# Will this change to a Trainium2 kernel pass its check?

The kernel runs 3 model parts in a row (gptneo, yuan, nllbd) on the 8 cores of one Trainium2 chip. It is written with Tile and Bass and kept as a source tree under src/, which a build step joins into one file. The check builds it, runs it in the instruction-level simulator with the race detector on, and compares the outputs with a reference. The source before the change passes.

## The change

~~~diff
--- a/src/schedule.py
+++ b/src/schedule.py
@@ -49,18 +49,23 @@
             turned.append(keys.turn_chunk(k, c, landed[c], free))
         warm.run(k, WARM_BANK, 48)
         tiles, root = y_norm.run(k)
-        qk, v, projected = project.run(k, tiles, root)
+        q = rope.rotated(k, 0, project.scaled(k, "q", project.product(k, "q", tiles), root))
         turned.append(keys.turn_chunk(k, AHEAD, landed[AHEAD], free))
-        qt, new = rope.run(k, qk)
-        k.pool.wait(projected)
-        memory.clear(k)
+        qt = rope.turned(k, q)
+        key = rope.rotated(k, 2, project.scaled(k, "k", project.product(k, "k", tiles), root))
+        new = rope.new_scores(k, key)
         emptied, kept = [], []
         for c in range(CHUNKS):
             if len(turned) < CHUNKS:
                 turned.append(keys.turn_chunk(k, len(turned), landed[len(turned)], free))
             scored = scores.chunk(k, c, turned[c][0], qt, emptied, kept)
         landed = [y_loads.cache(k, "v", c, (turned[c][1],)) for c in range(CHUNKS)]
-        normed, diag = soften.rows(k, kept[-1], new)
+        s = soften.folded(k, kept[-1])
+        projected = project.product(k, "v", tiles, emptied)
+        normed, diag = soften.rows(k, s, new)
+        v = project.scaled(k, "v", projected, root)
+        k.pool.wait(projected)
+        memory.clear(k)
         weights = soften.columns(k, normed)
         values.begin(k, v, diag)
         for c in range(CHUNKS):
@@ -68,7 +73,7 @@
             if c % values.HALF == values.HALF - 1:
                 values.finish(k, c // values.HALF, mixed)
         y_loads.out_weights(k, mixed)
-        n_loads.memory(k, (projected, scored, kept[-1]))
+        n_loads.memory(k, (projected, s))
         warm.run(k, WARM_BANK, 44)
     x.gather(k.arena.peek("mix")[:], k.arena.peek("y_mt")[:].rearrange("e h t -> e (h t)"))
     with k.stage("yuan_out"):
--- a/src/yuan/config.py
+++ b/src/yuan/config.py
@@ -10,7 +10,7 @@
 SCALE = 0.088388348
 KEY_BANKS = (0, 1, 2, 3)
 TURN_BANKS = (6, 7)
-QK_BANK, V_BANK, Q_BANK = 4, 5, 6
+PROJECT_BANKS, Q_BANK = {"q": 4, "k": 6, "v": 5}, 7
 SCORE_BANKS = (4, 5)
 FOLD_BANK, BACK_BANKS = 6, (7, 4)
 MIX_BANKS = (0, 1)
--- a/src/yuan/plan.py
+++ b/src/yuan/plan.py
@@ -10,7 +10,7 @@
     arena.plan("work", 0, ("y_h", [128, 16, 128], BF), ("y_qk", [128, 4, 2, 64], F32), ("y_t1", [128, 4, 2, 64], F32), ("y_t2", [128, 4, 2, 64], F32),
                ("y_rot", [128, 4, 2, 64], BF), ("y_qt", [128, 128, 2], BF), ("y_dg", [128, 2, 128], BF), ("y_pe", [128, RUN, 2, SPAN], F32),
                ("y_mt", [128, 2, 128], BF), ("y_vnew", [128, 2, 128], BF), ("y_ys", [128, 256], BF))
-    arena.plan("work", 0, ("y_high", [128, RUN, GROUPS, PACK], BF), ("y_low", [128, RUN, GROUPS, PACK], BF))
+    arena.plan("near", 4 * KB, ("y_high", [128, RUN, GROUPS, PACK], BF), ("y_low", [128, RUN, GROUPS, PACK], BF))
     arena.plan("near", 0, ("y_own0", [128, BLOCKS, PACK, 2], F32), ("y_own1", [128, BLOCKS, PACK, 2], F32), ("y_sum", [128, BLOCKS, PACK], F32))
     arena.plan("work", 6 * KB, ("y_sq1", [128, 1024], BF), ("y_sq2", [128, 1024], BF))
     arena.plan("fixed", 7 * KB - 64, ("y_stat", [128, 16], F32))
--- a/src/yuan/project.py
+++ b/src/yuan/project.py
@@ -1,18 +1,17 @@
-from src.common.kinds import FN, OP
-from src.yuan.config import QK_BANK, TILES, V_BANK
-def run(k, tiles, root):
-    nc, pe, act, dve = k.nc, k.pe, k.act, k.dve
-    h, w = k.sb("y_h"), [k.sb("y_w" + n) for n in "qkv"]
-    out = [k.bank(QK_BANK)[:, 0:256], k.bank(QK_BANK)[:, 256:512], k.bank(V_BANK)[:, 0:256]]
+from src.common.kinds import FN
+from src.yuan.config import PROJECT_BANKS, TILES
+def product(k, name, tiles, after=()):
+    out = k.bank(PROJECT_BANKS[name])[:, 0:256]
+    k.pe.wait(*after)
     for t in range(TILES):
-        pe.wait(tiles[t])
-        for i in range(3):
-            m = nc.tensor.matmul(out=out[i], lhsT=h[:, t, :], rhs=w[i][:, t, :], start=t == 0 and i != 1, stop=t == TILES - 1, skip_group_check=True)
-    done, r = pe.mark(m), k.sb("y_stat")[:, 2:3]
-    k.ends(done, "y_wq", "y_wk", "y_wv")
-    act.wait(done, root)
-    qk = act.mark(nc.scalar.activation(out=k.sb("y_qk")[:].rearrange("p a b c -> p (a b c)"), in_=k.bank(QK_BANK), func=FN.Copy, scale=r))
-    dve.wait(done, root)
-    v = dve.mark(nc.vector.tensor_scalar(out=k.sb("y_vnew")[:].rearrange("p a b -> p (a b)"), in0=out[2], scalar1=r, scalar2=None, op0=OP.mult))
-    return qk, v, done
+        k.pe.wait(tiles[t])
+        m = k.nc.tensor.matmul(out=out, lhsT=k.sb("y_h")[:, t, :], rhs=k.sb("y_w" + name)[:, t, :], start=t == 0, stop=t == TILES - 1)
+    p = k.pe.mark(m)
+    k.ends(p, "y_w" + name)
+    return p
+def scaled(k, name, ready, root):
+    dest = {"q": k.sb("y_qk")[:, 0:2], "k": k.sb("y_qk")[:, 2:4], "v": k.sb("y_vnew")}[name]
+    dest = dest[:].rearrange("p a b -> p (a b)") if name == "v" else dest.rearrange("p a b c -> p (a b c)")
+    k.act.wait(ready, root)
+    return k.act.mark(k.nc.scalar.activation(out=dest, in_=k.bank(PROJECT_BANKS[name])[:, 0:256], func=FN.Copy, scale=k.sb("y_stat")[:, 2:3]))
 
--- a/src/yuan/rope.py
+++ b/src/yuan/rope.py
@@ -1,24 +1,28 @@
 from src.common import turn
 from src.common.kinds import OP
 from src.yuan.config import Q_BANK, SCALE
-def run(k, ready):
-    nc, dve = k.nc, k.dve
-    qk, t1, t2, rot, stat, angle = (k.sb(n) for n in ("y_qk", "y_t1", "y_t2", "y_rot", "y_stat", "turn"))
-    cos, sin = (angle[:, a:a + 64].unsqueeze(1).unsqueeze(1).broadcast_to([128, 4, 2, 64]) for a in (0, 64))
+def rotated(k, at, ready):
+    nc, dve, heads = k.nc, k.dve, slice(at, at + 2)
+    x, t1, t2, rot, angle = (k.sb(n) for n in ("y_qk", "y_t1", "y_t2", "y_rot", "turn"))
+    cos, sin = (angle[:, a:a + 64].unsqueeze(1).unsqueeze(1).broadcast_to([128, 2, 2, 64]) for a in (0, 64))
     dve.wait(ready)
-    dve.mark(nc.vector.tensor_tensor(out=t1[:], in0=qk[:], in1=cos, op=OP.mult))
-    dve.wait(dve.mark(nc.vector.tensor_tensor(out=t2[:], in0=qk[:], in1=sin, op=OP.mult)))
-    dve.mark(nc.vector.tensor_tensor(out=rot[:, :, 0, :], in0=t1[:, :, 0, :], in1=t2[:, :, 1, :], op=OP.subtract))
-    turned = dve.mark(nc.vector.tensor_tensor(out=rot[:, :, 1, :], in0=t1[:, :, 1, :], in1=t2[:, :, 0, :], op=OP.add))
-    k.pe.wait(turned)
-    q = turn.blocks(k, Q_BANK, [rot[:, i].rearrange("p a b -> p (a b)") for i in range(2)])
-    dve.wait(q)
-    pq = k.half(Q_BANK)[:, 0:256].rearrange("e (h t) -> e h t", h=2)
-    qt = dve.mark(nc.vector.tensor_copy(out=k.sb("y_qt")[:].rearrange("e t h -> e h t"), in_=pq))
+    dve.mark(nc.vector.tensor_tensor(out=t1[:, heads], in0=x[:, heads], in1=cos, op=OP.mult))
+    dve.wait(dve.mark(nc.vector.tensor_tensor(out=t2[:, heads], in0=x[:, heads], in1=sin, op=OP.mult)))
+    dve.mark(nc.vector.tensor_tensor(out=rot[:, heads, 0, :], in0=t1[:, heads, 0, :], in1=t2[:, heads, 1, :], op=OP.subtract))
+    return dve.mark(nc.vector.tensor_tensor(out=rot[:, heads, 1, :], in0=t1[:, heads, 1, :], in1=t2[:, heads, 0, :], op=OP.add))
+def turned(k, ready):
+    rot = k.sb("y_rot")
+    k.pe.wait(ready)
+    k.dve.wait(turn.blocks(k, Q_BANK, [rot[:, i].rearrange("p a b -> p (a b)") for i in range(2)]))
+    source = k.half(Q_BANK)[:, 0:256].rearrange("e (h t) -> e h t", h=2)
+    return k.dve.mark(k.nc.vector.tensor_copy(out=k.sb("y_qt")[:].rearrange("e t h -> e h t"), in_=source))
+def new_scores(k, ready):
+    nc, dve, rot, stat = k.nc, k.dve, k.sb("y_rot"), k.sb("y_stat")
+    dve.wait(ready)
     for i in range(2):
-        new = dve.mark(nc.vector.scalar_tensor_tensor(
-            out=t1[:, 0:1].rearrange("p a b c -> p (a b c)"), in0=rot[:, i].rearrange("p a b -> p (a b)"), scalar=-SCALE,
+        p = dve.mark(nc.vector.scalar_tensor_tensor(
+            out=k.sb("y_t1")[:, 0:1].rearrange("p a b c -> p (a b c)"), in0=rot[:, i].rearrange("p a b -> p (a b)"), scalar=-SCALE,
             in1=rot[:, 2 + i].rearrange("p a b -> p (a b)"), op0=OP.mult, op1=OP.mult, accum_out=stat[:, 4 + i:5 + i]))
-        dve.wait(new)
-    return qt, new
+        dve.wait(p)
+    return p
 
--- a/src/yuan/soften.py
+++ b/src/yuan/soften.py
@@ -1,18 +1,21 @@
-from src.common import turn, warm
+from src.common import turn
 from src.common.kinds import AX, FN, OP
 from src.yuan.config import BACK_BANKS, FOLD_BANK, GROUPS, PACK, RUN, SCALE, SPAN
-def rows(k, kept, new):
-    nc, pe, act, dve = k.nc, k.pe, k.act, k.dve
-    s = k.bank(FOLD_BANK)[:, 0:256].rearrange("p (a h s) -> p a h s", a=RUN, h=2)
+def scores(k):
+    return k.bank(FOLD_BANK)[:, 0:256].rearrange("p (a h s) -> p a h s", a=RUN, h=2)
+def folded(k, kept):
+    s = scores(k)
+    k.pe.wait(kept)
+    for a in range(RUN):
+        for n in ("y_high", "y_low"):
+            m = k.nc.tensor.matmul(out=s[:, a].rearrange("p h s -> p (h s)"), lhsT=k.sb(n)[:, a].rearrange("p n b -> p (n b)"), rhs=k.sb("fold")[:],
+                                   start=a == 0 and n == "y_high", stop=a == RUN - 1 and n == "y_low", skip_group_check=True)
+    return k.pe.mark(m)
+def rows(k, ready, new):
+    nc, act, dve, s = k.nc, k.act, k.dve, scores(k)
     e, pn, dg, stat = k.sb("y_pe"), k.sb("y_pn"), k.sb("y_dg"), k.sb("y_stat")
     fresh, top, low, gap, total = (stat[:, a:a + 2] for a in (4, 6, 8, 10, 12))
-    pe.wait(kept)
-    for a in range(RUN):
-        for n in ("y_high", "y_low"):
-            m = nc.tensor.matmul(out=s[:, a].rearrange("p h s -> p (h s)"), lhsT=k.sb(n)[:, a].rearrange("p n b -> p (n b)"), rhs=k.sb("fold")[:],
-                                 start=a == 0 and n == "y_high", stop=a == RUN - 1 and n == "y_low", skip_group_check=True)
-    dve.wait(pe.mark(m), new)
-    warm.run(k, BACK_BANKS[0], 12)
+    dve.wait(ready, new)
     dve.wait(dve.mark(nc.vector.tensor_reduce(out=top, in_=s.rearrange("p a h s -> p h a s"), axis=AX.XY, op=OP.max)))
     p = dve.mark(nc.vector.scalar_tensor_tensor(out=low, in0=top, scalar=-SCALE, in1=fresh, op0=OP.mult, op1=OP.min))
     dve.wait(p)
~~~

## Review

No result is in hand yet. The change splits the projection into q, k and v products, moves the v product, the pool wait and the clear, and moves y_high and y_low. This look at src/schedule.py is to show the whole order of calls around the attention stage.

~~~text
$ cat -n src/schedule.py | sed -n '1,80p'
1	from src.common import consts, vectors, warm
2	from src.common.exchange import Exchange
3	from src.common.kernel import Kernel
4	from src.gptneo import down, loads as g_loads, norm as g_norm, plan as g_plan, reduce, up
5	from src.gptneo.config import TURN_BANKS
6	from src.nllbd.config import CQ_BANK, UP_BANKS, WARM_BANK
7	from src.nllbd import claim, cross, finish, loads as n_loads, memory, mlp, plan as n_plan, residual, rows, self_in, self_mix
8	from src.yuan import keys, loads as y_loads, norm as y_norm, out, plan as y_plan, project, rope, scores, soften, values
9	from src.yuan.config import AHEAD, CHUNKS, EARLY
10	def shards(cols, rows, vec):
11	    heads = (None, cols[1], None, None)
12	    return {**g_loads.shards(cols, rows, vec), **y_loads.shards(cols, heads), **n_loads.shards(cols, rows, vec)}
13	def run(tc, ins, outs, stack):
14	    k = Kernel(tc, ins, outs, stack)
15	    nc = tc.nc
16	    consts.place(k.arena)
17	    vectors.place(k.arena)
18	    g_plan.place(k.arena)
19	    y_plan.place(k.arena)
20	    n_plan.place(k.arena)
21	    x = Exchange(k, stack, ["parts0", "y0", "mix", "y1", "mixa", "mixc", "parts1", "y2"], 8)
22	    with k.stage("gptneo"):
23	        landed = g_loads.inputs(k)
24	        ups, downs = g_loads.weights(k)
25	        small = vectors.load_early(k)
26	        ident = consts.make(k)
27	        late = vectors.load_late(k)
28	        k.table("exp")
29	        spread = vectors.spread_early(k, small, ident, TURN_BANKS[1])
30	        h = g_norm.run(k, landed, spread, ident)
31	        k.table("gelu")
32	        hid, up_read = up.run(k, h, ups)
33	        key_loads = [y_loads.cache(k, "k", c, (up_read,)) for c in range(AHEAD)]
34	        y_loads.weights(k)
35	        k.table("exp")
36	        vectors.spread_late(k, late, TURN_BANKS[0])
37	        down.run(k, hid, downs)
38	    x.swap_rows(k.arena.peek("parts0")[:], k.arena.peek("g_part")[:])
39	    free, turned = {}, []
40	    with k.stage("yuan_keys"):
41	        landed = key_loads + [y_loads.cache(k, "k", c, ()) for c in range(AHEAD, CHUNKS)]
42	        for c in range(EARLY):
43	            turned.append(keys.turn_chunk(k, c, landed[c], free))
44	    with k.stage("gptneo_sum"):
45	        reduce.run(k)
46	    x.gather_rows(k.arena.peek("y0")[:], k.arena.peek("g_ys")[:])
47	    with k.stage("yuan"):
48	        for c in range(EARLY, AHEAD):
49	            turned.append(keys.turn_chunk(k, c, landed[c], free))
50	        warm.run(k, WARM_BANK, 48)
51	        tiles, root = y_norm.run(k)
52	        qk, v, projected = project.run(k, tiles, root)
53	        turned.append(keys.turn_chunk(k, AHEAD, landed[AHEAD], free))
54	        qt, new = rope.run(k, qk)
55	        k.pool.wait(projected)
56	        memory.clear(k)
57	        emptied, kept = [], []
58	        for c in range(CHUNKS):
59	            if len(turned) < CHUNKS:
60	                turned.append(keys.turn_chunk(k, len(turned), landed[len(turned)], free))
61	            scored = scores.chunk(k, c, turned[c][0], qt, emptied, kept)
62	        landed = [y_loads.cache(k, "v", c, (turned[c][1],)) for c in range(CHUNKS)]
63	        normed, diag = soften.rows(k, kept[-1], new)
64	        weights = soften.columns(k, normed)
65	        values.begin(k, v, diag)
66	        for c in range(CHUNKS):
67	            mixed = values.chunk(k, c, landed[c], weights)
68	            if c % values.HALF == values.HALF - 1:
69	                values.finish(k, c // values.HALF, mixed)
70	        y_loads.out_weights(k, mixed)
71	        n_loads.memory(k, (projected, scored, kept[-1]))
72	        warm.run(k, WARM_BANK, 44)
73	    x.gather(k.arena.peek("mix")[:], k.arena.peek("y_mt")[:].rearrange("e h t -> e (h t)"))
74	    with k.stage("yuan_out"):
75	        claim.run(k)
76	        out.run(k)
77	        memory_turned = memory.turned(k)
78	        residual.begin(k)
79	        memory.projected(k, memory_turned)
80	    x.gather(k.arena.peek("y1")[:], k.arena.peek("y_ys")[:])
~~~

Lines 47 to 72 of src/schedule.py gave the order: projection, turn, rope, clear, scores, soften, values, then n_loads.memory. The next question is placement: at which bytes do y_high, y_low and the tiles of the regions work and near lie in src/yuan/plan.py?

~~~text
$ cat -n src/yuan/plan.py | sed -n '1,60p'
1	from src.common.kinds import BF, F32
2	from src.yuan.config import BLOCKS, CHUNKS, GROUPS, PACK, RUN, SPAN
3	KB = 1024
4	def place(arena):
5	    arena.plan("flow", 0, *((f"y_kv{c}", [128, BLOCKS, 128], BF) for c in range(CHUNKS)))
6	    arena.plan("keys", 0, ("y_kt", [128, CHUNKS * BLOCKS, 128], BF))
7	    arena.plan("keys", 44 * KB, ("y_pn", [128, RUN, PACK, 2, SPAN], BF))
8	    arena.plan("near", 0, *((f"y_w{n}", [128, 16, 256], BF) for n in "qkvo"))
9	    arena.plan("near", 16 * KB, ("y_blk", [128, PACK, 2, RUN, GROUPS], BF))
10	    arena.plan("work", 0, ("y_h", [128, 16, 128], BF), ("y_qk", [128, 4, 2, 64], F32), ("y_t1", [128, 4, 2, 64], F32), ("y_t2", [128, 4, 2, 64], F32),
11	               ("y_rot", [128, 4, 2, 64], BF), ("y_qt", [128, 128, 2], BF), ("y_dg", [128, 2, 128], BF), ("y_pe", [128, RUN, 2, SPAN], F32),
12	               ("y_mt", [128, 2, 128], BF), ("y_vnew", [128, 2, 128], BF), ("y_ys", [128, 256], BF))
13	    arena.plan("work", 0, ("y_high", [128, RUN, GROUPS, PACK], BF), ("y_low", [128, RUN, GROUPS, PACK], BF))
14	    arena.plan("near", 0, ("y_own0", [128, BLOCKS, PACK, 2], F32), ("y_own1", [128, BLOCKS, PACK, 2], F32), ("y_sum", [128, BLOCKS, PACK], F32))
15	    arena.plan("work", 6 * KB, ("y_sq1", [128, 1024], BF), ("y_sq2", [128, 1024], BF))
16	    arena.plan("fixed", 7 * KB - 64, ("y_stat", [128, 16], F32))
17	    arena.plan("mail", 8 * KB, ("mix", [128, 8, 256], BF), ("y1", [128, 8, 256], BF))
~~~

This look at src/common/kernel.py asks how k.sb, k.bank and k.ends work.

~~~text
$ cat -n src/common/kernel.py | sed -n '1,80p'
1	from contextlib import contextmanager
2	from src.common.arena import Arena
3	from src.common.banks import Banks
4	from src.common.lane import Lane
5	from src.common.stream import Stream
6	class Kernel:
7	    def __init__(self, tc, ins, outs, stack):
8	        nc = tc.nc
9	        self.tc, self.nc, self.ins, self.outs = tc, nc, ins, outs
10	        self.arena, self.banks = Arena(nc, stack), Banks(nc)
11	        self.sb, self.bank, self.half = self.arena.__getitem__, self.banks.floats, self.banks.halves
12	        self.pe, self.act = Lane(tc, "pe", nc.tensor), Lane(tc, "act", nc.scalar)
13	        self.dve, self.pool = Lane(tc, "dve", nc.vector), Lane(tc, "pool", nc.gpsimd)
14	        self.sp = Lane(tc, "sp", nc.sync)
15	        self.lanes = [self.pe, self.act, self.dve, self.pool, self.sp]
16	        self.section, self.done = 0, None
17	        self.stream = Stream(self)
18	        self.tables = {"exp": "natural_log_exp_and_others", "gelu": "gelu_apprx_tanh_and_others"}
19	    def lists(self, point, *tensors):
20	        self.done.setdefault((point.sem, point.value), []).extend(t[:] for t in tensors)
21	    def ends(self, point, *names):
22	        self.named.update(names)
23	        self.lists(point, *(self.arena.peek(n) for n in names))
24	    def set_apart(self):
25	        if (self.dve.sem, self.dve.count) in self.done:
26	            self.dve.mark(self.nc.vector.memset(self.sb("pad")[:, 0:1], 0.0))
27	        if (self.act.sem, self.act.count) in self.done:
28	            self.act.mark(self.nc.scalar.copy(out=self.sb("pad")[:, 1:2], in_=self.sb("eps")[:, 0:1]))
29	    def table(self, which):
30	        self.nc.scalar.preload_act_table_set(self.tables[which])
31	    @contextmanager
32	    def stage(self, name):
33	        self.section += 1
34	        self.done, self.named = {}, set()
35	        for lane in self.lanes:
36	            lane.restart(self.section)
37	        self.stream.restart()
38	        self.arena.used.clear()
39	        self.banks.used.clear()
40	        with self.tc.tile_critical(name=name, done=self.done):
41	            yield
42	            self.set_apart()
43	            last = [(lane.sem, lane.count) for lane in self.lanes if lane.count]
44	            used = [self.arena.peek(n) for n in sorted(self.arena.used - self.named)] + [self.banks.banks[i] for i in sorted(self.banks.used)]
45	            for key in last:
46	                self.done.setdefault(key, []).extend(t[:] for t in used)
~~~

src/yuan/plan.py showed y_high and y_low on line 13 at work 0, over y_h of line 10; the change puts them at near 4 KB. src/common/kernel.py lines 21 to 46 showed ends and done lists. What does src/yuan/scores.py wait for before it writes y_high, y_low and the own tiles?

~~~text
$ cat -n src/yuan/scores.py | sed -n '1,70p'
1	from src.common.kinds import OP
2	from src.yuan.config import BLOCKS, CHUNKS, PACK, PER_CHUNK, RUN, SCORE_BANKS
3	def chunk(k, c, keys, queries, emptied, kept):
4	    nc, dve, pool, kt, qt = k.nc, k.dve, k.pool, k.sb("y_kt"), k.sb("y_qt")
5	    out = k.bank(SCORE_BANKS[c % 2])[:, 0:BLOCKS * RUN].rearrange("p (n q) -> p n q", q=RUN)
6	    k.pe.wait(queries, *keys, *emptied[c - 2:c - 1] if c > 1 else ())
7	    for j in range(BLOCKS):
8	        group = c * PER_CHUNK + j // RUN
9	        m = nc.tensor.matmul(out=out[:, j, :], lhsT=kt[:, c * BLOCKS + j, :], rhs=qt[:, group * PACK:group * PACK + PACK, :].rearrange("e b h -> e (b h)"),
10	                             start=j == 0, stop=j == BLOCKS - 1, skip_group_check=True)
11	    p = k.pe.mark(m)
12	    own = k.sb(f"y_own{c % 2}")
13	    dve.wait(p, *kept[c - 2:c - 1] if c > 1 else ())
14	    mine = k.sb("blocks")[:].unsqueeze(1).broadcast_to([128, BLOCKS, RUN])
15	    emptied.append(dve.mark(nc.vector.tensor_tensor(out=own[:].rearrange("p n b h -> p n (b h)"), in0=out, in1=mine, op=OP.mult)))
16	    lane, engine = (dve, nc.vector) if c == CHUNKS - 1 else (pool, nc.gpsimd)
17	    score = k.sb("y_sum")
18	    lane.wait(emptied[-1], *kept[-1:])
19	    lane.wait(lane.mark(engine.tensor_tensor(out=score[:], in0=own[:, :, :, 0], in1=own[:, :, :, 1], op=OP.add)))
20	    score = score[:].rearrange("p (n a) b -> p n a b", a=RUN)
21	    high, low = (k.sb(n)[:, :, c * PER_CHUNK:c * PER_CHUNK + PER_CHUNK, :].rearrange("p a n b -> p n a b") for n in ("y_high", "y_low"))
22	    lane.wait(lane.mark(engine.tensor_copy(out=high, in_=score)))
23	    kept.append(lane.mark(engine.tensor_tensor(out=low, in0=score, in1=high, op=OP.subtract)))
24	    return p
~~~

The placement lines in src/yuan/plan.py use RUN, GROUPS, PACK, BLOCKS and SPAN, whose values they do not give. This look at src/yuan/config.py asks for those values and for the bank numbers of the stage?

~~~text
$ cat -n src/yuan/config.py | sed -n '1,30p'
1	TILES = 16
2	CHUNKS = 8
3	RUN = 8
4	PACK = RUN // 2
5	SPAN = 128 // RUN
6	GROUPS = 128 // PACK
7	PER_CHUNK = GROUPS // CHUNKS
8	BLOCKS = PER_CHUNK * RUN
9	EARLY, AHEAD = 2, 4
10	SCALE = 0.088388348
11	KEY_BANKS = (0, 1, 2, 3)
12	TURN_BANKS = (6, 7)
13	QK_BANK, V_BANK, Q_BANK = 4, 5, 6
14	SCORE_BANKS = (4, 5)
15	FOLD_BANK, BACK_BANKS = 6, (7, 4)
16	MIX_BANKS = (0, 1)
17	OUT_BANK = 2
~~~

src/yuan/config.py gave RUN 8, PACK 4, GROUPS 32, BLOCKS 32 and TURN_BANKS 6 and 7; with the change, by src/yuan/plan.py lines 8 to 14, y_high and y_low thus take 2048 bytes each at near 4096 to 8192, in y_wq (0 to 8192) and past y_sum (ends 2560). src/yuan/scores.py lines 6 and 13 gate banks 4 and 5. The k product takes bank 6 and the q turn takes bank 7. The scores code put the sum and the high and low writes of its last chunk on dve and those of the others on pool (line 16). The change moves memory.clear after soften.rows. This look at src/nllbd/memory.py asks which tiles clear writes, and on which engine?

~~~text
$ cat -n src/nllbd/memory.py | sed -n '1,70p'
1	from src.common import evac, turn
2	from src.common.vectors import bias
3	from src.common.kinds import FN, OP
4	from src.nllbd.config import CK_BANK, CV_BANK, MEM_BANKS, MEM_TILES, TILES
5	def turned(k):
6	    mem, memt, points = k.sb("n_mem"), k.sb("n_memt"), []
7	    for a in range(MEM_TILES):
8	        p = turn.blocks(k, MEM_BANKS[a], [mem[:, a, t::TILES] for t in range(TILES)])
9	        lane = k.act if a == 1 else k.dve
10	        points.append(evac.copy(k, lane, memt[:, :, a * 128:a * 128 + 128], k.half(MEM_BANKS[a]).rearrange("p (t r) -> p t r", t=TILES), p))
11	    return points
12	def clear(k):
13	    for n in ("n_ck", "n_cv", "n_kp", "n_vp"):
14	        p = k.pool.mark(k.nc.gpsimd.memset(k.sb(n)[:], 0.0))
15	    return p
16	def projected(k, ready):
17	    nc, memt = k.nc, k.sb("n_memt")
18	    k.pe.wait(*ready)
19	    out = k.bank(CK_BANK)[:, 0:384]
20	    for t in range(TILES):
21	        m = nc.tensor.matmul(out=out, lhsT=k.sb("n_wck")[:, t, :], rhs=memt[:, t, :], start=t == 0, stop=t == TILES - 1)
22	    p = k.pe.mark(m)
23	    ck, b = k.sb("n_ck"), bias(k, "nllbd_b_ck")
24	    k.dve.wait(p)
25	    k.dve.mark(nc.vector.tensor_scalar(out=ck[0:64, 0, :], in0=out[0:64], scalar1=b[0:64], scalar2=None, op0=OP.add))
26	    k.act.wait(p)
27	    k.act.mark(nc.scalar.activation(out=ck[64:128, 1, :], in_=out[64:128], func=FN.Identity, bias=b[64:128], scale=1.0))
28	    out = k.bank(CV_BANK)[:, 0:384].rearrange("p (a f) -> p a f", a=MEM_TILES)
29	    for a in range(MEM_TILES):
30	        for t in range(TILES):
31	            m = nc.tensor.matmul(out=out[:, a, :], lhsT=memt[:, t, a * 128:a * 128 + 128], rhs=k.sb("n_wcv")[:, t, :],
32	                                 start=a == t == 0, stop=t == TILES - 1, skip_group_check=True)
33	    k.dve.wait(k.pe.mark(m))
34	    for i in range(2):
35	        own = slice(i * 64, i * 64 + 64)
36	        k.dve.mark(nc.vector.tensor_copy(out=k.sb("n_cv")[:, :, i, own], in_=out[:, :, own]))
~~~

The schedule put soften.rows and soften.columns after the scores. This look at src/yuan/soften.py asks which waits follow the folded product, and where y_dg, y_pn and y_blk are written?

~~~text
$ cat -n src/yuan/soften.py | sed -n '1,70p'
1	from src.common import turn, warm
2	from src.common.kinds import AX, FN, OP
3	from src.yuan.config import BACK_BANKS, FOLD_BANK, GROUPS, PACK, RUN, SCALE, SPAN
4	def rows(k, kept, new):
5	    nc, pe, act, dve = k.nc, k.pe, k.act, k.dve
6	    s = k.bank(FOLD_BANK)[:, 0:256].rearrange("p (a h s) -> p a h s", a=RUN, h=2)
7	    e, pn, dg, stat = k.sb("y_pe"), k.sb("y_pn"), k.sb("y_dg"), k.sb("y_stat")
8	    fresh, top, low, gap, total = (stat[:, a:a + 2] for a in (4, 6, 8, 10, 12))
9	    pe.wait(kept)
10	    for a in range(RUN):
11	        for n in ("y_high", "y_low"):
12	            m = nc.tensor.matmul(out=s[:, a].rearrange("p h s -> p (h s)"), lhsT=k.sb(n)[:, a].rearrange("p n b -> p (n b)"), rhs=k.sb("fold")[:],
13	                                 start=a == 0 and n == "y_high", stop=a == RUN - 1 and n == "y_low", skip_group_check=True)
14	    dve.wait(pe.mark(m), new)
15	    warm.run(k, BACK_BANKS[0], 12)
16	    dve.wait(dve.mark(nc.vector.tensor_reduce(out=top, in_=s.rearrange("p a h s -> p h a s"), axis=AX.XY, op=OP.max)))
17	    p = dve.mark(nc.vector.scalar_tensor_tensor(out=low, in0=top, scalar=-SCALE, in1=fresh, op0=OP.mult, op1=OP.min))
18	    dve.wait(p)
19	    g = dve.mark(nc.vector.tensor_tensor(out=gap, in0=low, in1=fresh, op=OP.subtract))
20	    act.wait(p)
21	    for i in range(2):
22	        act.mark(nc.scalar.activation(out=e[:, :, i, :], in_=s[:, :, i, :], func=FN.Exp, bias=low[:, i:i + 1], scale=SCALE, accum_out=total[:, i:i + 1]))
23	    act.wait(g)
24	    dve.wait(act.mark(nc.scalar.activation(out=gap, in_=gap, func=FN.Exp)))
25	    dve.wait(dve.mark(nc.vector.tensor_tensor(out=total, in0=total, in1=gap, op=OP.add)))
26	    dve.wait(dve.mark(nc.vector.reciprocal(out=total, in_=total)))
27	    for i in range(2):
28	        each = e[:, :, i, :].unsqueeze(2).broadcast_to([128, RUN, PACK, SPAN])
29	        p = dve.mark(nc.vector.tensor_scalar(out=pn[:, :, :, i, :], in0=each, scalar1=total[:, i:i + 1], scalar2=None, op0=OP.mult))
30	    dve.wait(dve.mark(nc.vector.tensor_tensor(out=gap, in0=gap, in1=total, op=OP.mult)))
31	    for i in range(2):
32	        d = dve.mark(nc.vector.tensor_scalar(out=dg[:, i, :], in0=k.sb("ident")[:], scalar1=gap[:, i:i + 1], scalar2=None, op0=OP.mult))
33	    return p, d
34	def columns(k, ready):
35	    nc, dve, pn, blk, half = k.nc, k.dve, k.sb("y_pn"), k.sb("y_blk"), GROUPS // 2
36	    k.pe.wait(ready)
37	    blocks = [pn[:, a].rearrange("p b h s -> p (b h s)") for a in range(RUN)]
38	    points = []
39	    back = [turn.blocks(k, BACK_BANKS[a // 8], blocks[a:a + 8]) for a in range(0, RUN, 8)]
40	    for g in (slice(0, half), slice(half, GROUPS)):
41	        for i in range(2):
42	            for j, p in enumerate(back):
43	                dve.wait(p)
44	                source = k.half(BACK_BANKS[j]).rearrange("p (a n b) -> p b a n", a=8, b=PACK)[:, :, :, g]
45	                own = k.sb("blocks")[:].rearrange("p (b h) -> p b h", h=2)[:, :, i].unsqueeze(2).unsqueeze(3).broadcast_to([128, PACK, 8, half])
46	                done = dve.mark(nc.vector.tensor_tensor(out=blk[:, :, i, 8 * j:8 * j + 8, g], in0=source, in1=own, op=OP.mult))
47	        points.append(done)
48	    return points
~~~

src/yuan/plan.py gave tiles of its own stage alone. This look at src/nllbd/plan.py asks which other tiles lie in near 0 to 8192 and near 16 KB, and in work 0 to 4096?

~~~text
$ cat -n src/nllbd/plan.py | sed -n '1,60p'
1	from src.common.kinds import BF, F32
2	KB = 1024
3	def place(arena):
4	    arena.plan("keys", 0, *((f"n_w{n}", [128, 8, 128], BF) for n in ("q", "k", "v", "cq", "ck", "cv")), ("n_wo", [128, 8, 1024], BF),
5	               ("n_wco", [128, 8, 1024], BF), ("n_up", [128, 8, 512], BF), ("n_down", [128, 4, 1024], BF), ("n_bo", [1, 1024], BF), ("n_bco", [1, 1024], BF))
6	    arena.plan("near", 0, ("n_mem", [128, 3, 1024], BF), ("n_memt", [128, 8, 384], BF), ("n_ck", [128, 2, 384], BF), ("n_cv", [128, 3, 2, 128], BF),
7	               ("n_kp", [128, 2, 128], BF), ("n_vp", [128, 2, 128], BF))
8	    arena.plan("flow", 0, ("n_xn", [128, 1024], BF), ("n_h", [128, 8, 128], BF), ("n_q", [128, 128], BF), ("n_e", [128, 2, 384], F32), ("n_p", [128, 2, 384], BF),
9	               ("n_pt", [128, 6, 128], BF), ("n_mt", [128, 128], BF), ("n_hid", [128, 4, 128], BF), ("n_part", [128, 8, 128], BF), ("n_ys", [128, 128], BF),
10	               ("n_out0", [128, 512], BF), ("n_out1", [128, 512], BF), ("n_y1", [128, 2048], BF), ("n_stat", [128, 32], F32))
11	    arena.plan("mail", 16 * KB, ("mixa", [128, 8, 128], BF), ("mixc", [128, 8, 128], BF), ("parts1", [128, 8, 128], BF), ("y2", [128, 8, 128], BF))
~~~

memory.clear writes n_ck to n_vp on pool, near 12288 to 16384 by src/nllbd/plan.py lines 6 and 7, in y_wk; src/nllbd/plan.py put no tile in work. Open hazards: banks 5, 6, 7, late reads of y_h, y_wv and the root, and y_vnew. This look asks what src/yuan/norm.py writes to banks 6 and 7, and what tiles and root stand for?

~~~text
$ cat -n src/yuan/norm.py | sed -n '1,60p'
1	from src.common import norm, turn
2	from src.common.consts import EPS
3	from src.common.vectors import gain
4	from src.common.kinds import FN, OP
5	from src.yuan.config import TILES, TURN_BANKS
6	def run(k):
7	    nc, act, dve = k.nc, k.act, k.dve
8	    x, h, stat = k.sb("y0"), k.sb("y_h"), k.sb("y_stat")
9	    low = turn.blocks(k, TURN_BANKS[0], [x[:, t::TILES] for t in range(8)])
10	    high = turn.blocks(k, TURN_BANKS[1], [x[:, t::TILES] for t in range(8, 16)])
11	    a = act.mark(nc.scalar.activation(out=k.sb("y_sq1")[:], in_=x[:, 0:1024], func=FN.Square, accum_out=stat[:, 0:1]))
12	    p = dve.mark(nc.vector.scalar_tensor_tensor(out=k.sb("y_sq2")[:], in0=x[:, 1024:2048], scalar=1.0, in1=x[:, 1024:2048],
13	                                                op0=OP.mult, op1=OP.mult, accum_out=stat[:, 1:2]))
14	    dve.wait(a, p)
15	    p = dve.mark(nc.vector.tensor_tensor(out=stat[:, 3:4], in0=stat[:, 0:1], in1=stat[:, 1:2], op=OP.add))
16	    root = norm.inverse_root(k, stat[:, 2:3], stat[:, 3:4], EPS["yuan"], p, scale=1.0 / 2048)
17	    g = gain(k, "yuan_g_a")
18	    tiles = turn.scaled_dve(k, TURN_BANKS[0], h, g[:, 0:8], None, low) + turn.scaled_act(k, TURN_BANKS[1], h[:, 8:16, :], g[:, 8:16], None, high)
19	    return tiles, root
~~~

The softmax code waits back on dve before it writes y_blk, on top of y_wv. This look at src/yuan/values.py asks whether the matmul that reads y_vnew waits for v, now an act mark, and which banks it writes?

~~~text
$ cat -n src/yuan/values.py | sed -n '1,60p'
1	from src.common import evac
2	from src.yuan.config import BLOCKS, CHUNKS, MIX_BANKS, PACK, PER_CHUNK, RUN
3	HALF = CHUNKS // 2
4	def bank(k, half):
5	    return k.bank(MIX_BANKS[half])[:, 0:128].rearrange("e (t h) -> e t h", h=2)
6	def begin(k, v_ready, dg_ready):
7	    k.pe.wait(v_ready, dg_ready)
8	    for half in range(2):
9	        for i in range(2):
10	            k.nc.tensor.matmul(out=bank(k, half)[:, :, i], lhsT=k.sb("y_vnew")[:, i, :], rhs=k.sb("y_dg")[:, i, half * 64:half * 64 + 64],
11	                               start=i == 0, stop=False, skip_group_check=True)
12	def chunk(k, c, landed, weights):
13	    v, blk, out = k.sb(f"y_kv{c}"), k.sb("y_blk"), bank(k, c // HALF)
14	    k.pe.wait(landed, weights[c // HALF])
15	    for j in range(BLOCKS):
16	        group = c * PER_CHUNK + j // RUN
17	        at = group * PACK % 64
18	        m = k.nc.tensor.matmul(out=out[:, at:at + PACK, :].rearrange("e b h -> e (b h)"), lhsT=v[:, j, :],
19	                               rhs=blk[:, :, :, j % RUN, group].rearrange("p b h -> p (b h)"), start=False,
20	                               stop=c % HALF == HALF - 1 and j == BLOCKS - 1, skip_group_check=True)
21	    p = k.pe.mark(m)
22	    k.ends(p, f"y_kv{c}")
23	    return p
24	def finish(k, half, ready):
25	    out = k.sb("y_mt")[:, :, half * 64:half * 64 + 64].rearrange("e h t -> e t h")
26	    p = evac.copy(k, k.dve, out, bank(k, half), ready)
27	    if half:
28	        k.ends(p, "y_mt")
~~~

src/yuan/norm.py lines 9 to 19 put banks 6 and 7 behind the 16 points of tiles; src/yuan/values.py line 7 waits for v. After the move nothing in the stage waits on memory.clear, so the stage end decides. It hands used tiles to tile_critical in src/common/kernel.py lines 40 to 46. This grep in docs/ asks which pages describe tile_critical, done and the tracking of overlapping tensors?

~~~text
$ grep -rnE 'tile_critical|done=|overlap' docs
(library or docs, not printed)
~~~

The docs grep pointed to docs/trainium-docs/programming-models/02-tile.md lines 118 to 160. This look there asks what the entry of a section waits for when a used tile such as n_ck is listed under several keys?

~~~text
$ cat -n docs/trainium-docs/programming-models/02-tile.md | sed -n '116,168p'
(library or docs, not printed)
~~~

02-tile.md says that, with done=, a tile under several keys counts as finished once all of them are reached, and that accesses to tensors which alloc_sbuf_tensor_at placed on shared bytes under different names are ordered at a section's edges. The hazards named are y_wq, y_wk and y_wv bytes, banks 4 to 7, late reads of y_h and the root, and the late clear; the lines read close them. Does the check agree?

## Verdict

1. The change splits the projection (q bank 4, k bank 6, v bank 5), moves v and the clear behind the scores, and puts y_high and y_low at near 4096 to 8192.
2. Those bytes lie in y_wq (0 to 8192), past y_sum (ends 2560). The q product precedes qt, which scores.py line 6 waits for; lines 13 and 18 pass that order to the writers. n_mem (0 to 6144) loads after s, behind the fold's reads.
3. y_h (work 0 to 4096) now lives until the v product; the work plans of src/yuan/plan.py show no other tile of the stage there once y_high and y_low have moved, and src/nllbd/plan.py puts none in work. The root is stat column 2; rope and soften write columns 4 to 13.
4. Banks 6 and 7: the q product waits for all 16 norm points before the k product and the q turn. Keys use banks 0 to 3. The fold waits kept[-1], a dve mark behind dve's wait for the scaled k. Bank 7 is reused after normed, behind the qt copy. Bank 5: v waits emptied.
5. y_blk over y_wv waits for back, behind the v product. The clear, near 12288 to 16384 in y_wk, waits for projected; n_ck stays in used, and the stage end lists it under pool's last count.
6. values.begin waits for v. No engine waits in a circle: v needs emptied, rows needs s. The section edge weighs most and is ordered by 02-tile.md lines 147 to 154.

Forecast: passes.

## The check

~~~text
tile_stack_gptneo_yuan_nllbd.py: 48 modules, 1126 lines
Relative error of output 0 in the simulator: 2.825e-03
Relative error of output 1 in the simulator: 4.173e-03
Relative error of output 2 in the simulator: 6.447e-03
1 passed
~~~

## What the pass rests on

The check agreed: it printed 1 passed, with relative errors 2.825e-03, 4.173e-03 and 6.447e-03. The safety of the late v product rests on y_high and y_low having left y_h at work 0. Does the kernel fail, and as a bad read, when just their placement goes back to work 0?

y_high and y_low sit at near 4096 to 8192, in y_wq, which the q product has read before the scores. The v product now reads y_h at work 0 to 4096 after the fold. With the two tiles back at work 0, the score chunks on pool and dve write y_high (work 0 to 2048) and y_low (2048 to 4096) over y_h. The fold's wait for kept[-1] orders these writes before the v product, so no race is expected; the v product should read bytes last written through y_high and y_low, a bad read.

~~~diff
--- a/src/yuan/plan.py
+++ b/src/yuan/plan.py
@@ -10,7 +10,7 @@
     arena.plan("work", 0, ("y_h", [128, 16, 128], BF), ("y_qk", [128, 4, 2, 64], F32), ("y_t1", [128, 4, 2, 64], F32), ("y_t2", [128, 4, 2, 64], F32),
                ("y_rot", [128, 4, 2, 64], BF), ("y_qt", [128, 128, 2], BF), ("y_dg", [128, 2, 128], BF), ("y_pe", [128, RUN, 2, SPAN], F32),
                ("y_mt", [128, 2, 128], BF), ("y_vnew", [128, 2, 128], BF), ("y_ys", [128, 256], BF))
-    arena.plan("near", 4 * KB, ("y_high", [128, RUN, GROUPS, PACK], BF), ("y_low", [128, RUN, GROUPS, PACK], BF))
+    arena.plan("work", 0, ("y_high", [128, RUN, GROUPS, PACK], BF), ("y_low", [128, RUN, GROUPS, PACK], BF))
     arena.plan("near", 0, ("y_own0", [128, BLOCKS, PACK, 2], F32), ("y_own1", [128, BLOCKS, PACK, 2], F32), ("y_sum", [128, BLOCKS, PACK], F32))
     arena.plan("work", 6 * KB, ("y_sq1", [128, 1024], BF), ("y_sq2", [128, 1024], BF))
     arena.plan("fixed", 7 * KB - 64, ("y_stat", [128, 16], F32))
~~~

The build should succeed; the simulator should stop with a bad read: a PE matmul of the v product likely reads y_h where y_high or y_low wrote last, with a message of the kind "potentially conflicting with".

~~~text
tile_stack_gptneo_yuan_nllbd.py: 48 modules, 1126 lines
E   concourse.bass_interp.WorkerFailure: Worker process crashed during simulation: 1 (exit code 1), 2 (exit code 1), 3 (exit code 1), 4 (exit code 1), 5 (exit code 1), 6 (exit code 1), 7 (exit code 1), 8 (exit code 1)
E   Worker 1 raised RuntimeError: Attempt to read data for sbuf tensor timed_kernel/y_h_143 (id: 54) accessed memory that's potentially conflicting with
E     - timed_kernel/y_high_154 (debug: Some(OpDebugInfo(OpDebugInfoData { op_name: None, tensorizer_id: None, filename: Some("tile_stack_gptneo_yuan_nllbd.py"), lineno: Some(60), bass_funcname: Some("common_arena__Arena.plan"), kernel_name: Some("test_tile_stack_gptneo_yuan_nllbd:timed_kernel"), 
E    [len(self.mem_ids) = 110]
E   caused by RuntimeError: in instruction I-1532: OpDebugInfo(OpDebugInfoData { op_name: None, tensorizer_id: None, filename: Some("tile_stack_gptneo_yuan_nllbd.py"), lineno: Some(853), bass_funcname: Some("yuan_project__product"), kernel_name: Some("test_tile_stack_gptneo_yuan_nllbd:timed_kernel"), 
E   (The other workers' errors are in this exception's `raised`, and on stderr.)
1 failed
~~~

## Why

The change moves the v product in src/schedule.py behind the score chunks, so y_h (work 0 to 4096) is read later. src/yuan/plan.py therefore places y_high and y_low at near 4096 to 8192, inside y_wq, whose q product comes before the scores: it leads to qt, which src/yuan/scores.py line 6 waits for. With this placement the check passed. With the two tiles back at work 0, it failed in yuan_project__product: a read of y_h found memory potentially conflicting with y_high. That run isolates the placement; no run isolates the waits on banks 4 to 7 or the late memory.clear.

In these runs, y_high and y_low held on bytes of a tile whose product matmuls all stood before the score chunks, and failed on bytes that a later product still read.

Read before the verdict: src/schedule.py:1-80, src/yuan/plan.py:1-60, src/common/kernel.py:1-80, src/yuan/scores.py:1-70, src/yuan/config.py:1-30, src/nllbd/memory.py:1-70, src/yuan/soften.py:1-70, src/nllbd/plan.py:1-60, src/yuan/norm.py:1-60, src/yuan/values.py:1-60, docs/trainium-docs/programming-models/02-tile.md:116-168.
